# Will this change to a Trainium2 kernel pass its check?

The kernel runs 4 model parts in a row (falcon, t5enc, olmo, t5dec) on the 8 cores of one Trainium2 chip. It is written with Tile and Bass and kept as a source tree under src/, which a build step joins into one file. The check builds it, runs it in the instruction-level simulator with the race detector on, and compares the outputs with a reference. The source before the change passes.

## The change

~~~diff
--- a/src/common/plan.py
+++ b/src/common/plan.py
@@ -8,13 +8,14 @@
     ),
     "falcon.down": ((32, 201.875),),
     "t5enc.o": (
+        (8, 16),
         (28, 32), (56, 64), (84, 92),
         (139, 163),
         (192, 197),
         (201.875, TOP),
     ),
     "t5enc.g": (
-        (8, 16), (32, 56),
+        (32, 56),
         (64, 84), (163, 183),
         (183, 192), (197, 201.875),
     ),
--- a/src/olmo/attention.py
+++ b/src/olmo/attention.py
@@ -101,5 +101,5 @@
         ps = s.bank(banks[h], [P, P], F32, "mx")
         accumulate(nc, ps[:], ((s.v[r][:, h * E : (h + 1) * E], s.pts[i][h][:, r, :]) for r in range(i + 1)))
         affine(nc, engine, mt[:, h, :], ps[:])
-    s.ex.gather(f"mix{i}", s.mix_all[i][:].rearrange("p r h t -> p r (h t)"), flat(mt[:]), **BY_RANK)
+    s.ex.gather(f"mix{i}", s.mix_all[i].rearrange("p r h t -> p r (h t)"), flat(mt[:]), **BY_RANK)
 
--- a/src/olmo/ffn.py
+++ b/src/olmo/ffn.py
@@ -47,13 +47,13 @@
 def down_sum(s, ps, i, lo, ks):
     w = lambda k: s.wd[k // 2][:, k % 2, lo : lo + ps.shape[1]]
     pairs = [(s.hT[k][:, i * P : (i + 1) * P], w(k)) for k in ks]
-    accumulate(s.nc, ps[:], pairs, start=ks[0] == 0, stop=ks[-1] == FT - 1)
+    accumulate(s.nc, ps[:], pairs, start=0 in ks, stop=ks[-1] == FT - 1)
 def down_copy(s, ps, i, n, c=0):
     w = ps.shape[1]
     affine(s.nc, "dve" if (n + c) % 2 and i == 0 else "act", s.part[i][n][:, c * w : (c + 1) * w], ps[:])
 def down_late_last(s, i, ns, banks):
     ps = {n: s.bank(b, [P, 512], F32, "dn") for n, b in zip(ns, banks)}
-    for ks in (range(0, 4), range(4, 6), range(6, FT)):
+    for ks in ((4, 5, 0, 1), (2, 3), (6, 7)):
         for n in ns:
             down_sum(s, ps[n], i, n * 512, ks)
             if ks[-1] == FT - 1:
--- a/src/olmo/final.py
+++ b/src/olmo/final.py
@@ -1,4 +1,4 @@
-from src.common.base import ALU, F32, P, flat
+from src.common.base import ALU, F32, P
 from src.common.exchange import SPREAD
 from src.common.handover import Rows
 from src.common.norms import rsqrt_on_act, square_sum
@@ -30,7 +30,7 @@
     rsqrt_on_act(nc, st[:, 1:2], tot[:], D, EPS)
     v.scalar_tensor_tensor(out=out, in0=t, scalar=st[:, 1:2], in1=s.late[:, i, :], op0=ALU.mult, op1=ALU.add)
 def rows_for_all(s):
-    s.rows = Rows([flat(s.mix_all[0][:])], 1, D)
+    s.rows = Rows([s.rows_all], 1, D)
     s.ex.gather("rows0", s.rows[0], s.rows0[:], group="rows", **SPREAD)
 def store_rows_for_all(s):
     store_on_rank0(s, [(s.out[0:P, :], s.rows[0])])
--- a/src/olmo/kernel.py
+++ b/src/olmo/kernel.py
@@ -16,13 +16,14 @@
     DEPTH, State, down_loads, early_steps, gate_up_loads, landings, load_pool_library, load_wo, make_late_constants,
     spread_angles, spread_gains, tiles,
 )
+from src.t5enc.plan import spare_landings
 def make(program, before):
     s = State(program)
     take(s, before, "o")
     return s, early_steps(s, before)
 def queries_keys_values(s, before, tail):
     take_over(s, before, "g", (EARLY_HEAP, *HEAPS))
-    tiles(s, before.rows)
+    tiles(s, before.rows, spare_landings(before))
     s.ex.open(sets(tail.sets), landings(s, tail.landings))
     load_pool_library(s)
     s.nc.scalar.preload_act_table_set("natural_log_exp_and_others")
@@ -126,7 +127,7 @@
     for q, engine in enumerate(("act", "act", "dve", "dve")):
         y_part(s, 1, q, engine)
     tail("C4 C5 R4 R5")
-    s.stream.load(gate_up_loads(s, 4) + down_loads(s), after=s.sent, depth=DEPTH)
+    s.stream.load(gate_up_loads(s, 4) + down_loads(s, (0, 1, 3)), after=s.sent, depth=DEPTH)
     take(s, before, "d")
     early[0].act(None)
     s.x.own_rows(s, s.sbuf("xown", [P, NT, CW])[:], TOK)
--- a/src/olmo/oproj.py
+++ b/src/olmo/oproj.py
@@ -2,7 +2,7 @@
 from src.common.exchange import BY_RANK
 from src.common.norms import rsqrt_on_act, square_sum
 from src.common.psum import add_turned, affine
-from src.olmo.config import CW, D, EPS, H, KT, N_CORES, YC, YW
+from src.olmo.config import CW, D, EPS, H, KT, N_CORES, NT, YC, YW
 def o_project(s, i, banks):
     nc = s.nc
     ps = [s.bank(b, [P, P], F32, "y") for b in banks]
@@ -18,7 +18,8 @@
         d = slice((1 - c) * P, (2 - c) * P)
         nc.vector.tensor_tensor(out=yb[:, d], in0=ps[1 - c][:], in1=s.ga[:, d], op=ALU.mult)
     s.ys.append(ys)
-    s.ex.gather(f"y{i}", s.y_all[i][:], ys[:], group="y", **BY_RANK)
+    s.ex.broadcast(f"y{i}", s.y_all[i][:], ys[:], group="y", **BY_RANK)
+    s.ex.arrive(f"y{i}", hold=i == NT - 1)
 def x_part(s, i, qs, banks):
     for q, b in zip(qs, banks):
         ps = s.x2ps[i, q] = s.bank(b, [P, 4, P], F32, "x2")
--- a/src/olmo/plan.py
+++ b/src/olmo/plan.py
@@ -6,7 +6,7 @@
     **in_a_row(139, wg0=4096, wu0=4096, wg1=4096, wu1=4096, wg2=4096, wu2=4096),
     **in_a_row(64, wg3=4096, wu3=4096, wu4=4096, wg6=8192), "wg4": 84,
     **in_a_row(163, wg5=4096, wu5=4096, wu6=8192),
-    "wd0": 0, "wd1": 16, "wd2": 40, "wd3": 32,
+    "wd0": 0, "wd1": 16, "wd2": 8, "wd3": 32,
     **in_a_row(194, grow=1536, gm8=512, ang4=1024),
     **in_a_row(205.875, comb=544, sel4=32),
     **in_a_row(192, ones=256, rep8=256, zeros=256, junk=512),
@@ -15,7 +15,6 @@
     ),
     "late": 183,
     **in_a_row(197, part_all1_2=1024, part_all1_3=1024, gm=512, ysend0=544, ysend1=544, blk=512, fold=288),
-    "mix_all0": 8, "mix_all1": 12,
     **in_a_row(
         40, y_all0=4160, y_all1=4160, part_all0=4096, y_own0=544, y_own1=544,
         ssq_all=512, part_all1_0=1024, part_all1_1=1024,
--- a/src/olmo/tiles.py
+++ b/src/olmo/tiles.py
@@ -1,4 +1,4 @@
-from src.common.base import ALU, BF16, F32, P
+from src.common.base import ALU, BF16, F32, P, cut_in, flat
 from src.common.constants import ones_where
 from src.common.handover import Step, load_step
 from src.common.layer import Layer
@@ -35,15 +35,16 @@
     fold = s.sbuf("fold", [P, P + 8])
     g.memset(fold[:, :8], 0.0)
     ones_where(g, fold[:, 8:], [[-1, P]], 0, 8, range(0, P * N_CORES, P))
-def tiles(s, x):
+def tiles(s, x, mixed):
     s.x = x
     s.sbuf("ssq_all", [4 * N_CORES, P], F32)
-    s.mix_all = s.several("mix_all", NT, [P, N_CORES, H, P])
+    s.mix_all = [view.rearrange("p r (h t) -> p r h t", h=H) for view in mixed]
     s.y_all = s.several("y_all", NT, [P, N_CORES, YW], F32)
     s.y_own = s.several("y_own", NT, [P, YW], F32)
     s.sbuf("part_all0", [P, N_CORES, CW])
     s.part_all1 = s.several("part_all1_", 4, [P, 512])
-    s.out_all = s.mix_all[1][:].rearrange("p r h t -> p r (h t)")
+    s.rows_all, s.out_all = (flat(t[:]).bitcast(BF16)[:, 0:D] for t in s.y_all)
+    s.out_all = cut_in(s.out_all, N_CORES)
     s.sbuf("xT", [P, KT, T])
     s.sbuf("stat", [P, 4], F32)
     s.sbuf("rsc", [P, 4], F32)
@@ -57,15 +58,16 @@
         out=s.rsc[:, 0:1], in0=s.const.minus_half[:, 0:1], scalar1=1.0, scalar2=None, op0=ALU.mult
     )
 def landings(s, more):
-    shared = [s.ssq_all, *s.mix_all, *s.y_all, *s.y_own, s.part_all0, *s.part_all1]
+    shared = [s.ssq_all, *s.y_all, *s.y_own, s.part_all0, *s.part_all1]
     return [t[:] for t in shared] + more
 def early_steps(s, before):
-    s.w, s.wgu, s.wgu_tile = {}, {}, {}
+    s.w, s.wgu, s.wgu_tile, s.wd = {}, {}, {}, {}
     weights = [load_step(s, m, lambda m=m: attention_weights(s, m), 1.0, depth=DEPTH) for m in ("w_q", "w_k", "w_v")]
     return [
         *weights, load_step(s, "small", lambda: small_loads(s)), Step("constants", lambda _: make_constants(s)),
         load_step(s, "gate_up", lambda: gate_up_loads(s, 0), 2.0, depth=DEPTH),
         load_step(s, "gate_up_on", lambda: gate_up_loads(s, 1), 1.0, depth=DEPTH),
+        load_step(s, "down2", lambda: down_loads(s, (2,)), 1.0, depth=DEPTH),
     ]
 def small_loads(s):
     ins = s.ins
@@ -119,8 +121,8 @@
         for r in range(lo, hi):
             s.wgu[j, r], s.wgu_tile[j, r] = t[:, r - lo, :, :], t
     return loads
-def down_loads(s):
-    s.wd = s.several("wd", 4, [P, 2, D])
+def down_loads(s, qs):
+    s.wd |= {q: s.tile(f"wd{q}", [P, 2, D]) for q in qs}
     src = s.ins["w_down"].rearrange("(q p i) n -> p q (i n)", p=P, i=2)
-    return [Load(s.wd[q][:].rearrange("p i n -> p (i n)"), src[:, q, :], [s.wd[q][:]]) for q in range(4)]
+    return [Load(s.wd[q][:].rearrange("p i n -> p (i n)"), src[:, q, :], [s.wd[q][:]]) for q in qs]
 
--- a/src/t5dec/plan.py
+++ b/src/t5dec/plan.py
@@ -15,9 +15,9 @@
     "g_c_row": 179, "g_m_row": 179.5,
     **{f"memT{n}": at for n, at in enumerate((139, 143, 147, 151, 155, 159, 84, 88))},
     "hT": 16, "squares": 20,
-    "wco": 8,
-    "mix1_all": 116, "u1_all": 46, "mix2_all": 50, "u2_all": 26, "outg": 132, "rows1": 136, "rows2": 136.5,
-    "hid_all": 36,
+    "wco": 40,
+    "mix1_all": 116, "u1_all": 8, "mix2_all": 50, "u2_all": 26, "outg": 132, "rows1": 136, "rows2": 136.5,
+    "hid_all0": 12, "hid_all1": 14, "hid_all2": 36, "hid_all3": 38, "hid_all4": 54,
     "wg0": 92, "wu0": 97, "wg1": 102, "wu1": 56,
     "wg2": 163, "wu2": 168, "wg3": 173, "wu3": 178,
     **{f"wd{n}": at for n, at in enumerate((16, 18.5, 21, 23.5, 72, 74.5, 84, 86.5))},
@@ -26,7 +26,7 @@
     **{f"{name}{n}": 147 + 0.5 * (3 * n + i) for n in range(5) for i, name in enumerate(("gs", "gl", "us"))},
 })
 EARLY_HEAP = (32, 36)
-HEAPS = ((30, 32), (137, 139), (54, 56), (183, TOP))
+HEAPS = ((30, 32), (137, 139), (183, TOP))
 SETS = Block(
     ["mix1", "u1", "q1", *(f"mem{n}" for n in range(4)), "mix20", "mix21", "u20", "u21", "q2",
      *(f"h{n}" for n in range(5)), "out0", "out1", "near", "far"],
--- a/src/t5enc/plan.py
+++ b/src/t5enc/plan.py
@@ -58,6 +58,8 @@
     return e.block2("part", i - 1) if i < 4 else e.block3("part")
 def mix_view(e, i):
     return e.block("mix", i - 2) if i > 1 else e.mix01[:, i, :].rearrange("p (r f) -> p r f", r=8)
+def spare_landings(e):
+    return [e.block("part", 0), e.block2("part", 0)]
 def xy_view(e, i):
     return cut_in(e.xy[i][:], 8)
 def out_view(e, i):
@@ -80,6 +82,6 @@
     A8 M3 A9 N4 P10 P11 X1 M4 A10 A11 F0 N5 O2 O3 M5
 """
 FEED_FORWARD = """
-    F1 X2 F2 F3 X3 O4 O5 X4 F4 X5 G1 Z0 Z1 Z2 Z5 D0 T0 G2 C0 R0 Z3 D1 T1 G3 C1 R1 Z6 W0 D2 T2 G4 W1 Z4 G5
+    F1 X2 F2 F3 X3 O4 O5 X4 F4 X5 G1 Z0 Z1 Z2 Z5 D0 T0 G2 C0 R0 Z3 D1 T1 G3 C1 R1 Z6 W0 D2 T2 G4 W1 Z7 Z4 G5
 """
 
~~~

## Review

The change moves olmo landings mix_all, wd2 and t5dec tiles, and swaps a gather for broadcast plus arrive. In the second half of src/olmo/kernel.py, where do the y exchange and the down loads stand?

~~~text
$ cat -n src/olmo/kernel.py | sed -n '81,160p'
81	    scores(s, 1)
82	    row_max(s, 0, 0)
83	    row_max(s, 0, 1)
84	    exponents(s, 0, 0)
85	    exponents(s, 0, 1)
86	    row_max(s, 1, 0)
87	    project(s, s.vps[1], "w_v", 1, range(5, 11))
88	    s.keep_warm(1, 1)
89	    normalize(s, 0, 0)
90	    normalize(s, 0, 1)
91	    exponents(s, 1, 0)
92	    row_max(s, 1, 1)
93	    exponents(s, 1, 1)
94	    probs_T(s, 0, (4, 1))
95	    mix_heads(s, 0, (2, 3))
96	    project(s, s.vps[1], "w_v", 1, range(11, KT))
97	    s.nc.scalar.copy(s.v[1][:], s.vps[1][:])
98	    s.x2T = s.over("x2T", [P, KT, T], kib=0)
99	    s.keep_warm(1, 0)
100	    normalize(s, 1, 0)
101	    normalize(s, 1, 1)
102	    probs_T(s, 1, (4, 5))
103	    mix_heads(s, 1, (6, 7))
104	    make_late_constants(s)
105	def output_projection(s, tail):
106	    s.ys = []
107	    x_part(s, 0, range(4), (0, 1, 2, 3))
108	    tail("D4 C3", *lent(s, 4, 5))
109	    o_project(s, 0, (6, 7))
110	    o_project(s, 1, (4, 5))
111	    tail("D5", *lent(s, 6, 7))
112	    x_part(s, 1, range(4), (4, 5, 6, 7))
113	    s.sent = s.ex.settle("y")
114	    tail("T4 T5 R3")
115	def hidden(s, before, tail, early):
116	    take(s, before, "down")
117	    s.space.end_heap(*in_bytes(HEAPS[0])[0])
118	    s.space.more_heap(*in_bytes(LATE_HEAP))
119	    y_norm(s, 0)
120	    for q, engine in enumerate(("act", "act", "dve", "dve")):
121	        y_part(s, 0, q, engine)
122	    first, second = range(0, 4), range(4, 8)
123	    gate_up_open(s, first)
124	    gate_up(s, first, range(0, 6), slice(0, P))
125	    y_norm(s, 1)
126	    for q, engine in enumerate(("act", "act", "dve", "dve")):
127	        y_part(s, 1, q, engine)
128	    tail("C4 C5 R4 R5")
129	    s.stream.load(gate_up_loads(s, 4) + down_loads(s), after=s.sent, depth=DEPTH)
130	    take(s, before, "d")
131	    early[0].act(None)
132	    s.x.own_rows(s, s.sbuf("xown", [P, NT, CW])[:], TOK)
133	    gate_up(s, first, range(0, 6), slice(P, T))
134	    gate_up_open(s, second)
135	    gate_up(s, second, range(0, 6))
136	    gate_up(s, range(0, 8), range(6, 14))
137	    s.nc.scalar.preload_act_table_set("silu_and_others")
138	    finish_hidden(s, range(14, KT))
139	    for i in range(NT):
140	        s.ex.broadcast("part0", s.y_own[i][:], s.ys[i][:], group="parts", rearrange="R (S t) c -> S (t R) c")
141	def down_and_final(s, early, units, start):
142	    early[1].act(None)
143	    s.nc.scalar.preload_act_table_set("natural_log_exp_and_others")
144	    s.late = s.tile("late", [P, 4, CW], F32)
145	    s.part = [[s.over(f"part{i}_{n}", [P, 512], kib=12 + 4 * i + n) for n in range(4)] for i in range(NT)]
146	    s.sbuf("rows0", [P, CW])
147	    def send_part(n, name, cols=slice(0, 512)):
148	        into, rows = s.part_all1[n][:, cols], s.part[1][n][:, cols]
149	        s.ex.broadcast(name, into, rows, group="parts", rearrange="R (S t) f -> S (R t) f")
150	    s.own_ss = {}
151	    down_late_last(s, 0, (0, 1, 2), (0, 1, 2))
152	    for n in range(4):
153	        if n == 3:
154	            down(s, 0, n, (n,))
155	        for b in (2 * n, 2 * n + 1):
156	            cols = slice((b - 2 * n) * CW, (b - 2 * n + 1) * CW)
157	            rows = s.part[0][n][:, cols]
158	            s.ex.broadcast("part0", s.part_all0[b::8, :, :], rows, group="parts", rearrange="R (S t) c -> S t R c")
159	    s.ex.arrive("part0")
160	    for n in range(2):
~~~

The change swaps the gather of y for broadcast plus arrive with hold. How do gather, broadcast and arrive differ in src/common/exchange.py, and what does the hold argument do?

~~~text
$ cat -n src/common/exchange.py | sed -n '1,80p'
1	from contextlib import ExitStack
2	from concourse import bass
3	from src.common.base import CORES, ENG, WHOLE_CHIP
4	from src.common.ordering import note_own_send, skip_own_sends, skip_triggers
5	from src.common.routes import address, arms
6	BY_RANK = dict(repeat="R p f -> S p R f")
7	ROWS = dict(repeat="R p f -> S (R p) f")
8	SPREAD = dict(repeat="R (i j) f -> S (R i) (j f)", sizes={"i": 16, "j": 8})
9	class Block:
10	    def __init__(self, sets, groups=(), like=()):
11	        self.sets, self.groups, self.like = list(sets), list(groups), dict(like)
12	        assert len(set(self.sets)) == len(self.sets) and set(self.like) <= set(self.sets)
13	        self.slots = len(self.sets) - len(self.like) + len(self.groups)
14	class Set:
15	    def __init__(self, slot):
16	        self.slot, self.triggers = slot, []
17	        self.forget()
18	    def expect(self, count, into, ranks=range(CORES)):
19	        for rank in ranks:
20	            self.owed[rank] += count
21	            self.into[rank].append(into)
22	    def forget(self):
23	        self.owed, self.into = dict.fromkeys(range(CORES), 0), {r: [] for r in range(CORES)}
24	class Group:
25	    def __init__(self, slot):
26	        self.slot, self.due, self.sources = slot, dict.fromkeys(range(CORES), 0), {r: [] for r in range(CORES)}
27	    def note(self, rank, source, count):
28	        self.due[rank] += count
29	        self.sources[rank].append(source)
30	class Exchange:
31	    def __init__(self, tc):
32	        self.tc, self.nc, self.cc, self._open = tc, tc.nc, None, None
33	    def open(self, block, landings):
34	        assert self._open is None, "the block before is still open"
35	        self._open, landings = ExitStack(), list(landings)
36	        self.cc = self._open.enter_context(
37	            self.tc.collective(replica_groups=WHOLE_CHIP, sems=block.slots, shared_outs=landings)
38	        )
39	        free, self._sets = iter(self.cc.sems), {}
40	        for name in block.sets:
41	            shared = name in block.like
42	            self._sets[name] = Set(self._sets[block.like[name]].slot if shared else next(free))
43	        self._groups = {name: Group(next(free)) for name in block.groups}
44	    def close(self):
45	        for name in self._groups:
46	            self.settle(name)
47	        owing = [name for name, one in self._sets.items() if any(one.owed.values())]
48	        assert not owing, f"nobody awaits {owing}"
49	        self._open.close()
50	        self._open = None
51	    def broadcast(self, name, dst, src, *, group=None, **pattern):
52	        one, group = self._sets[name], group and self._groups[group]
53	        one.expect(self.cc.remote_dma_broadcast_einops(
54	            dst, src, remote_sem=one.slot, local_sem=group.slot if group else None, **pattern
55	        ), dst)
56	        one.triggers.append(self.cc.last_trigger.ins)
57	        note_own_send(self.tc, self.cc.last_trigger.ins)
58	        if group:
59	            for rank in range(CORES):
60	                group.note(rank, src, self.nc.gpsimd.remote_dma_broadcast_local_sem_inc)
61	    def arrive(self, name, into=None, hold=False):
62	        one = self._sets[name]
63	        owed, landed = set(one.owed.values()), one.into[0]
64	        assert len(owed) == 1, f"{name} brings the cores different counts: {one.owed}"
65	        one.forget()
66	        return self.cc.wait_inc(one.slot, *owed, acquire=landed if into is None else into, block_collective=hold)
67	    def arrive_on(self, rank, *names):
68	        for one in (self._sets[name] for name in names):
69	            self.cc.wait_inc(one.slot, one.owed[rank], acquire=one.into[rank])
70	    def forget(self, *names):
71	        for name in names:
72	            self._sets[name].forget()
73	    def gather(self, name, dst, src, **how):
74	        self.broadcast(name, dst, src, **how)
75	        return self.arrive(name)
76	    def skip_own(self, name, inst):
77	        skip_triggers(self.tc, inst.ins, self._sets[name].triggers)
78	    def send(self, name, moves, *, group=None, then=None, apart=False):
79	        group, plans = group and self._groups[group], {rank: moves(rank) for rank in range(CORES)}
80	        set_of = lambda rank: self._sets[name(rank) if callable(name) else name]
~~~

The lines showed that gather is broadcast followed by arrive, and that hold becomes block_collective of wait_inc in src/common/exchange.py line 66. Where does src/t5enc/plan.py place part and the lent views?

~~~text
$ cat -n src/t5enc/plan.py | sed -n '1,80p'
1	from src.common.arena import in_a_row, places, slots
2	from src.common.base import BF16, F32, P, cut_in
3	from src.common.exchange import Block
4	from src.t5enc.config import DC, KT_D, NT, N_NEXT, N_PB, N_PT, N_SN, SSQ_GROUPS, T
5	EARLY_HEAP, HEAP = (31, 32), (194, 201.875)
6	PLACES = places(dict(
7	    w_k=0, w_q=8, w_v=16, qt=28,
8	    w_d0=0, w_d1=16,
9	    xy=32,
10	    w_o=56, w_g=64, kt=84, xres=87, **in_a_row(90, mixq0=512, mixq1=512, mixt0=512, mixt1=512),
11	    mix01=92, hid=92,
12	    **in_a_row(92, res2=512, res3=512, res4=512, res5=512),
13	    block=100, block2=120, block3=132, scratch=139, w_u=163, bias=183, v=201.875,
14	    **in_a_row(
15	        183, gu0=512, gu1=512, gu2=512, gl0=256, gl1=256, gl2=256, rb2_0=512, rb2_1=512,
16	        outp0=512, outp1=512, sst0=512, sst1=512, res0=512, res1=512,
17	    ),
18	))
19	BLOCK, BLOCK2, BLOCK3, SCRATCH = 20 * 1024, 12 * 1024, 7 * 1024, 24 * 1024
20	IN_BLOCK = dict(
21	    mix=(slots(0, NT - 2, 4096), [8, 2 * P], BF16),
22	    xt=((0,), [KT_D // 2, T], BF16),
23	    pout=(slots(0, 2, 4096), [8, DC], BF16),
24	    half=((8192,), [4, DC], F32),
25	    part=((12288, 16384), [8, DC], BF16),
26	    rb=((12288,), [T], F32),
27	    xs=((16384,), [NT, DC], BF16),
28	)
29	IN_BLOCK2 = dict(
30	    xt=((0,), [KT_D // 2, T], BF16),
31	    part=(slots(0, 3, 4096), [8, DC], BF16),
32	)
33	IN_BLOCK3 = dict(
34	    part=((0,), [8, DC], BF16),
35	    xyraw=((4096,), [2, T], BF16),
36	)
37	_PB = N_SN * T * 4
38	_PT = _PB + N_PB * T * 2
39	IN_SCRATCH = dict(
40	    sn=(slots(0, N_SN, T * 4), [T], F32),
41	    pb=(slots(_PB, N_PB, T * 2), [NT, P], BF16),
42	    pt=(slots(_PT, N_PT, T * 2), [NT, P], BF16),
43	    junk=((_PT,), [8 * DC], BF16),
44	)
45	START_BANKS = (5, 6, 7, 0, 1, 2, 3, 4)
46	PT_BANKS, O_BANK, FREE_BANK, SCORE_BANKS = (0, 1), 2, 3, (4, 6)
47	HAND_OVER_BANKS = (4, 5, 6, 7, 3)
48	KINDS = dict(mix=NT, xy=NT, part=3, out=2, ssq=len(SSQ_GROUPS))
49	SETS = Block([(kind, i) for kind, n in KINDS.items() for i in range(n)])
50	TAIL_SETS = [(kind, i) for kind in ("part", "out") for i in range(KINDS[kind], NT)]
51	def landings(e):
52	    return in_blocks(e) + [t[:] for t in (e.mix01, *e.xy, *e.ssq)]
53	def in_blocks(e):
54	    return [e.xs[:, NT - 1, DC - 16 :], e.xt[1][:, 0, 0:16], e.xyraw[:, 0, 0:16]]
55	def part_view(e, i):
56	    if i in (0, NT - 1):
57	        return e.block("part", 1 if i == 0 else 0)
58	    return e.block2("part", i - 1) if i < 4 else e.block3("part")
59	def mix_view(e, i):
60	    return e.block("mix", i - 2) if i > 1 else e.mix01[:, i, :].rearrange("p (r f) -> p r f", r=8)
61	def xy_view(e, i):
62	    return cut_in(e.xy[i][:], 8)
63	def out_view(e, i):
64	    return xy_view(e, i) if i < N_NEXT else part_view(e, i - 2)
65	def ssq_group(i):
66	    return next(n for n, group in enumerate(SSQ_GROUPS) if i in group)
67	def ssq_view(e, i):
68	    n = ssq_group(i)
69	    view = e.ssq[n][:].rearrange("p (r k c) -> p r k c", r=8, c=32)
70	    return view[:, :, SSQ_GROUPS[n].index(i), :]
71	START = """
72	    T0 U0 B1 T1 U1 B1 K0 T2 R0 K1 E R1 U2 E T3 K2 R2 E U3 T4 K3 R3 U4 E T5 K4 R4 K5 E U5
73	    R5 E Q0 V0
74	"""
75	ATTENTION = """
76	    L0 S0 Q2 S1 Q1 P0 V5 S2 V1 P1 V4 S3 V3 P2 S4 V2 L1 P3 S5 A0 Q3 A1 N0 P4 M0 A2 P5 S6 Q4 S7 A3 N1
77	    Q5 P6 M1 S8 A4 Y0 P7 Y3 A5 S9 N2 O0 P8 A6 X0 S10 H1 A7 M2 N3 P9 S11 O1
78	"""
79	HAND_OVER = """
80	    A8 M3 A9 N4 P10 P11 X1 M4 A10 A11 F0 N5 O2 O3 M5
~~~

The change adds Z7 to the FEED_FORWARD order of src/t5enc/plan.py. What does the Z letter run in src/t5enc/kernel.py?

~~~text
$ cat -n src/t5enc/kernel.py | sed -n '1,80p'
1	from src.common.base import P
2	from src.common.constants import ones_where
3	from src.common.handover import take, take_over
4	from src.common.ordering import run_script
5	from src.common.psum import idle
6	from src.common.sections import Relay
7	from src.t5enc.attention import attend, mix, normalize, scores, softmax, transpose_p
8	from src.t5enc.config import KT_D, NF, NT
9	from src.t5enc.ffn import combine, down, ffn_unit, ffn_up, send_out, send_partials, store_out
10	from src.t5enc.plan import (
11	    ATTENTION, FEED_FORWARD, FREE_BANK, HAND_OVER, HAND_OVER_BANKS, O_BANK, PT_BANKS, SCORE_BANKS, SETS, START,
12	    START_BANKS, TAIL_SETS, in_blocks, landings,
13	)
14	from src.t5enc.project import first_k, project_qk, project_v, row_broadcast, row_stats, scale_qk, transpose_x
15	from src.t5enc.tiles import (
16	    Encoder, constants, early_steps, early_tiles, ffn_tiles, landing_tiles, load_down, load_rest, tiles,
17	)
18	from src.t5enc.wo import ffn_columns, ffn_row, ffn_row_on_pool, ffn_stats, project_o, residual_t, send_xy
19	def make(program, before):
20	    e = Encoder(program)
21	    take(e, before, "up")
22	    early_tiles(e)
23	    return e, early_steps(e)
24	def attention(e, before):
25	    take_over(e, before, "down")
26	    tiles(e, before.rows)
27	    e.relay = Relay(e.tc, "ffn", ("sum", "scale", "gate", "product"))
28	    banks = e.eight_banks()
29	    e.use_banks([banks[n] for n in START_BANKS])
30	    constants(e)
31	    e.x.own_columns(e, e.xs)
32	    load_rest(e)
33	    start(e)
34	    landing_tiles(e)
35	    for ssq in e.ssq:
36	        e.nc.gpsimd.memset(ssq[:], 0.0)
37	    ones_where(e.nc.gpsimd, e.flip[:], [[1, P]], 1 - P, 1)
38	    e.ex.open(SETS, landings(e))
39	    e.pt_bank = [e.bank(n, [P, 512], name="pt") for n in PT_BANKS]
40	    e.o_bank = e.bank(O_BANK, [P, 512], name="o")
41	    e.use_banks([e.bank(FREE_BANK, [P, 512], name="free")])
42	    e.s = [e.bank(n, [P, 1024], name="s") for n in SCORE_BANKS]
43	    run_script(ATTENTION, attention_steps(e))
44	def feed_forward(e, early):
45	    e.last_matmul = None
46	    ffn_tiles(e)
47	    banks = e.eight_banks()
48	    e.pt_bank, e.o_bank = [banks[n] for n in PT_BANKS], banks[O_BANK]
49	    steps = {**attention_steps(e), **feed_forward_steps(e), "Z": lambda n: early[n].act(e.last_matmul)}
50	    e.use_banks([banks[n] for n in HAND_OVER_BANKS])
51	    run_script(HAND_OVER, steps)
52	    e.use_banks(banks)
53	    run_script(FEED_FORWARD, steps)
54	    e.ex.close()
55	class Tail:
56	    sets = TAIL_SETS
57	    def __init__(self, e):
58	        self.e, self.steps, self.landings = e, feed_forward_steps(e), in_blocks(e)
59	    def __call__(self, script, *banks):
60	        self.e.use_banks(banks)
61	        run_script(script, self.steps)
62	def start(e):
63	    evacs, first = [], []
64	    def project_k(i):
65	        if i == 0:
66	            first.extend(e.next_bank() for _ in range(2))
67	            first_k(e, first, 0, KT_D // 2)
68	        elif i == 1:
69	            first_k(e, first, KT_D // 2, KT_D)
70	            evacs.extend(lambda n=n, bank=bank: scale_qk(e, 1, n, bank) for n, bank in enumerate(first))
71	        else:
72	            evacs.append(project_qk(e, 1, i))
73	    run_script(START, {
74	        "B": lambda n: idle(e.nc, e.next_bank()[:], e.const.ident, n),
75	        "T": lambda i: transpose_x(e, i),
76	        "U": lambda i: row_stats(e, i),
77	        "R": lambda i: row_broadcast(e, e.split[:, 2 * i : 2 * i + 2], e.rb[:, i * P : (i + 1) * P]),
78	        "K": project_k,
79	        "E": lambda: evacs.pop(0)(),
80	        "Q": lambda i: project_qk(e, 0, i)(),
~~~

The lines of src/t5enc/plan.py put part 5 in block part 0, part 1 in block2 part 0, and the out views from N_NEXT on in part views shifted by two. What do D, C, T, R and W send, await and read in src/t5enc/ffn.py?

~~~text
$ cat -n src/t5enc/ffn.py | sed -n '1,77p'
1	from src.common.base import ACTF, ALU, P, cut_in, flat
2	from src.common.exchange import BY_RANK
3	from src.common.psum import accumulate, add_turned, affine, product, times_row
4	from src.common.routes import rows_to_rank0, store_on_rank0
5	from src.common.sections import gated_tiles
6	from src.common.stream import cut
7	from src.t5enc.config import DC, NF, NT, N_NEXT
8	from src.t5enc.plan import out_view, part_view, ssq_group, xy_view
9	from src.t5enc.wo import ffn_columns
10	def ffn_up(e, i, j):
11	    nc, bank = e.nc, e.next_bank()
12	    gate_and_up(e, bank, i, j)
13	    n = NF * i + j
14	    gu, g = e.gu[n % 3], e.gl[n % 3]
15	    def activate():
16	        times_row(nc, cut_in(gu[:], 2), cut_in(bank[:, 0 : 2 * P], 2), e.rb2[i % 2][:])
17	        nc.scalar.activation(out=g[:], in_=gu[:, 0:P], func=ACTF.Gelu_apprx_tanh)
18	    def gate():
19	        nc.vector.tensor_tensor(hid_column(e, i, j), g[:], gu[:, P : 2 * P], ALU.mult)
20	    return activate, gate
21	def gate_and_up(e, bank, i, j):
22	    xy = xy_view(e, i).rearrange("p r (m t) -> p (r m) t", m=2)
23	    for half, w in ((0, e.w_g), (1, e.w_u)):
24	        last = product(e.nc, bank[:, half * P : (half + 1) * P], w[:, :, j * P : (j + 1) * P], xy)
25	    return last
26	def hid_column(e, i, j):
27	    return e.hid[i][:, j * P : (j + 1) * P]
28	def ffn_unit(e, i):
29	    nc, banks = e.nc, [e.next_bank() for _ in range(NF)]
30	    done = {
31	        ("sum", NF): [e.w_g, e.w_u, e.xy[i]],
32	        ("scale", NF): [*banks, e.rb2[i % 2]],
33	        ("gate", NF): [],
34	        ("product", NF): [*e.gu, *e.gl, e.hid[i]],
35	    }
36	    if i + 1 < NT:
37	        done["product", 3] = [e.ssq[ssq_group(i + 1)], e.sst[(i + 1) % 2]]
38	    gu, gl = lambda j: e.gu[j % 3], lambda j: e.gl[j % 3]
39	    with e.relay.section(done):
40	        gated_tiles(
41	            e.relay, nc, NF, 3,
42	            products=lambda j: gate_and_up(e, banks[j], i, j),
43	            scale=lambda j: times_row(nc, cut_in(gu(j)[:], 2), cut_in(banks[j][:, 0 : 2 * P], 2), e.rb2[i % 2][:]),
44	            activate=lambda j: nc.scalar.activation(out=gl(j)[:], in_=gu(j)[:, 0:P], func=ACTF.Gelu_apprx_tanh),
45	            multiply=lambda j: nc.vector.tensor_tensor(hid_column(e, i, j), gl(j)[:], gu(j)[:, P : 2 * P], ALU.mult),
46	            beside=lambda j: ffn_columns(e, i + 1) if j == 3 and i + 1 < NT else None,
47	        )
48	def down(e, i):
49	    nc, out, bank = e.nc, flat(e.block("pout", i)), e.next_bank()
50	    residual = [e.xyraw[:, m, i * P : (i + 1) * P] for m in range(2)]
51	    add_turned(nc, cut_in(bank[:, 0:DC], 2), residual, e.const.ident[:], True, True)
52	    e.res[i] = e.tile(f"res{i}", [P, DC])
53	    affine(nc, "act", e.res[i][:], bank[:, 0:DC])
54	    for n in range(4):
55	        bank, cols = e.next_bank(), slice(512 * n, 512 * n + 512)
56	        pairs = ((hid_column(e, i, k), e.w_d[k][:, cols]) for k in range(NF))
57	        e.last_matmul = accumulate(nc, bank[:], pairs)
58	        affine(nc, "dve" if n == 3 else "act", out[:, cols], bank[:])
59	def send_partials(e, i):
60	    e.ex.broadcast(("part", i), part_view(e, i), e.block("pout", i), rearrange="R p S f -> S p R f")
61	    e.ex.arrive(("part", i))
62	def combine(e, i):
63	    part, half = part_view(e, i), e.block("half")
64	    add = lambda out, a, b: e.nc.vector.tensor_tensor(out, a, b, ALU.add)
65	    e.arrived = add(half, part[:, 0:4, :], part[:, 4:8, :])
66	    add(half[:, 0:2, :], half[:, 0:2, :], half[:, 2:4, :])
67	    add(half[:, 0, :], half[:, 0, :], half[:, 1, :])
68	    add(own_rows(e, i), half[:, 0, :], e.res[i][:])
69	def own_rows(e, i):
70	    return e.outp[i % 2][:] if i < N_NEXT else out_view(e, i)[:, 0, :]
71	def send_out(e, i):
72	    if i < N_NEXT:
73	        e.ex.gather(("out", i), out_view(e, i), own_rows(e, i), **BY_RANK)
74	    else:
75	        rows_to_rank0(e.ex, ("out", i), own_rows(e, i), lambda r: out_view(e, i)[:, r, :])
76	def store_out(e, i):
77	    store_on_rank0(e, cut(e.out[i * P : (i + 1) * P, :], flat(out_view(e, i)), 1024))
~~~

The lines of src/t5enc/kernel.py up to 80 showed Z as early[n].act after the last matmul. Which functions stand behind D, C, T, R and W in the second half?

~~~text
$ cat -n src/t5enc/kernel.py | sed -n '80,134p'
80	        "Q": lambda i: project_qk(e, 0, i)(),
81	        "V": lambda b: project_v(e, b)(),
82	    })
83	def attention_steps(e):
84	    def unit(u):
85	        scores(e, u)
86	        softmax(e, u)
87	    return {
88	        "S": unit,
89	        "P": lambda u: transpose_p(e, u),
90	        "A": lambda u: attend(e, u),
91	        "N": lambda i: normalize(e, i),
92	        "M": lambda i: mix(e, i),
93	        "H": lambda i: e.ex.arrive(("mix", i), hold=True),
94	        "Y": lambda i: residual_t(e, i),
95	        "V": lambda b: project_v(e, b)(),
96	        "Q": lambda i: project_qk(e, 0, i)(),
97	        "O": lambda i: project_o(e, i),
98	        "X": lambda i: send_xy(e, i),
99	        "L": lambda n: load_down(e, n),
100	    }
101	def feed_forward_steps(e):
102	    later = [lambda: None]
103	    def up(j):
104	        if j == 0:
105	            ffn_columns(e, 0)
106	            ffn_stats(e, 0)
107	        activate, gate = ffn_up(e, 0, j)
108	        if j == 0:
109	            ffn_row(e, 0)
110	        later.pop()()
111	        activate()
112	        later.append(gate)
113	        if j == 2:
114	            ffn_columns(e, 1)
115	            ffn_stats(e, 1)
116	        if j == NF - 1:
117	            later.pop()()
118	    def unit(i):
119	        if i == 1:
120	            ffn_row(e, i)
121	        ffn_unit(e, i)
122	        if i + 1 < NT:
123	            ffn_stats(e, i + 1)
124	        if i + 1 < NT:
125	            ffn_row_on_pool(e, i + 1)
126	    return {
127	        "F": up,
128	        "G": unit,
129	        "D": lambda i: down(e, i),
130	        "T": lambda i: send_partials(e, i),
131	        "C": lambda i: combine(e, i),
132	        "R": lambda i: send_out(e, i),
133	        "W": lambda i: store_out(e, i),
134	    }
~~~

The lines of src/olmo/kernel.py showed x_part before tail D4 C3 and o_project after it. Who reads mix_all and y_all in src/olmo/oproj.py, and on which engine?

~~~text
$ cat -n src/olmo/oproj.py | sed -n '1,53p'
1	from src.common.base import ALU, AX, BF16, F32, P
2	from src.common.exchange import BY_RANK
3	from src.common.norms import rsqrt_on_act, square_sum
4	from src.common.psum import add_turned, affine
5	from src.olmo.config import CW, D, EPS, H, KT, N_CORES, YC, YW
6	def o_project(s, i, banks):
7	    nc = s.nc
8	    ps = [s.bank(b, [P, P], F32, "y") for b in banks]
9	    for k in range(KT):
10	        for c in range(2):
11	            w = s.wo[:, k, c * P : (c + 1) * P]
12	            nc.tensor.matmul(ps[c][:], s.mix_all[i][:, k // H, k % H, :], w, start=k == 0, stop=k == KT - 1)
13	    ys = s.sbuf(f"ysend{i}", [P, YW], F32)
14	    yb = ys[:, 0:YC].bitcast(BF16)
15	    junk = s.tile("junk", [P, P])
16	    for c in range(2):
17	        square_sum(nc, junk[:], ps[c][:], ys[:, YC + c : YC + c + 1])
18	        d = slice((1 - c) * P, (2 - c) * P)
19	        nc.vector.tensor_tensor(out=yb[:, d], in0=ps[1 - c][:], in1=s.ga[:, d], op=ALU.mult)
20	    s.ys.append(ys)
21	    s.ex.gather(f"y{i}", s.y_all[i][:], ys[:], group="y", **BY_RANK)
22	def x_part(s, i, qs, banks):
23	    for q, b in zip(qs, banks):
24	        ps = s.x2ps[i, q] = s.bank(b, [P, 4, P], F32, "x2")
25	        blocks = [s.x[i][:, r * CW + h : (r + 1) * CW : 2] for r in (2 * q, 2 * q + 1) for h in range(2)]
26	        add_turned(s.nc, ps, blocks, s.const.ident[:], True, False)
27	def y_norm(s, i):
28	    v = s.nc.vector
29	    ya = s.y_all[i]
30	    st = s.tile(f"n2_{i}", [P, 2], F32)
31	    first = v.tensor_reduce(out=st[:, 0:1], in_=ya[:, :, YC:YW], axis=AX.XY, op=ALU.add)
32	    rsqrt_on_act(s.nc, st[:, 1:2], st[:, 0:1], D, EPS)
33	    yn = s.yn[i] = s.over(f"yn{i}", [P, N_CORES, CW], kib=12 + 4 * i)
34	    for q in range(4):
35	        rr = slice(2 * q, 2 * q + 2)
36	        affine(s.nc, "dve", yn[:, rr, :], ya[:, rr, 0:YC].bitcast(BF16), st[:, 1:2])
37	    return first
38	def y_part(s, i, q, engine):
39	    ps = s.x2ps[i, q]
40	    blocks = [s.yn[i][:, r, h:CW:2] for r in (2 * q, 2 * q + 1) for h in range(2)]
41	    add_turned(s.nc, ps, blocks, s.const.ident[:], False, True)
42	    affine(s.nc, engine, s.x2T[:, 4 * q : 4 * q + 4, i * P : (i + 1) * P], ps[:])
43	def own_sums(s, i, bank):
44	    ps = s.own_ss[i] = s.bank(bank, [P, 1], F32, "oss")
45	    for c in range(YC, YW):
46	        s.nc.tensor.matmul(ps[:], s.blk[:], s.y_own[i][:, c : c + 1], start=c == YC, stop=c == YW - 1)
47	def own_rows(s, i):
48	    yo = s.y_own[i]
49	    ss = s.tile(f"oss{i}", [P, 1], F32)
50	    rsqrt_on_act(s.nc, ss[:], s.own_ss[i][:], D, EPS)
51	    s.nc.vector.scalar_tensor_tensor(
52	        out=s.late[:, i, :], in0=yo[:, 0:YC].bitcast(BF16), scalar=ss[:], in1=s.xown[:, i, :], op0=ALU.mult, op1=ALU.add
53	    )
~~~

The lines of src/common/exchange.py passed hold to wait_inc as block_collective. Where in lib/concourse are wait_inc, block_collective and shared_outs defined?

~~~text
$ grep -rnE 'block_collective|shared_outs|def wait_inc' lib/concourse
(library or docs, not printed)
~~~

The lines of src/t5enc/ffn.py show that combine for i of N_NEXT or more writes slot 0 of out_view, and src/olmo/kernel.py runs C3 before the second o_project. Hazards: overwrite of block2 part 0 by C3, block part 0 by T5, peers' landings against C1, wd2 at 8, t5dec heap, hold on y1. What are N_NEXT, NT and DC?

~~~text
$ grep -rnE 'N_NEXT|\bNT\b.*=|\bDC\b.*=|NF\b.*=|N_SN' src/t5enc/config.py
3:NT = T // P
5:DC = D // CORES
8:NF = FC // P
12:N_SN, N_PB, N_PT = 2, 4, 8
15:N_NEXT = 2
~~~

The grep in lib/ pointed to lib/concourse/tile.py lines 716 to 806 for wait_inc. What does block_collective make Pool do, and what does the default form leave unexecuted?

~~~text
$ cat -n lib/concourse/tile.py | sed -n '727,806p'
(library or docs, not printed)
~~~

N_NEXT is 2, so src/t5enc/plan.py lines 55 to 64 put out view 3 on block2 part 0, bytes of the lent mix_all 1; C3 fires. The lines of src/olmo/kernel.py showed mix_heads called for i 0 before the last v projection and for i 1 at the end of attention. How does src/olmo/attention.py gather the mix, and on which engine is it copied?

~~~text
$ cat -n src/olmo/attention.py | sed -n '88,104p'
88	    eng = s.nc.gpsimd if (i, h) == (0, 0) else s.nc.vector
89	    weight = st[:, 4 + h : 5 + h]
90	    eng.tensor_scalar(out=s.pn[i][:, h, :], in0=s.pr[i][:, h, :], scalar1=weight, scalar2=None, op0=ALU.mult)
91	def probs_T(s, i, banks):
92	    nr = i + 1
93	    s.pts[i] = s.several(f"pts{i}", H, [P, nr, P])
94	    for h in range(H):
95	        pt = s.bank(banks[h], [P, nr, P], BF16, "pt")
96	        blocks = [s.pn[i][:, h, r * P : (r + 1) * P] for r in range(nr)]
97	        turned(s.nc, pt[:], blocks, s.const.ident[:], s.pts[i][h][:])
98	def mix_heads(s, i, banks):
99	    nc, mt = s.nc, s.sbuf(f"mixT{i}", [P, H, P])
100	    for h, engine in enumerate(("act", "dve")):
101	        ps = s.bank(banks[h], [P, P], F32, "mx")
102	        accumulate(nc, ps[:], ((s.v[r][:, h * E : (h + 1) * E], s.pts[i][h][:, r, :]) for r in range(i + 1)))
103	        affine(nc, engine, mt[:, h, :], ps[:])
104	    s.ex.gather(f"mix{i}", s.mix_all[i][:].rearrange("p r h t -> p r (h t)"), flat(mt[:]), **BY_RANK)
~~~

The lines of src/olmo/kernel.py left the order between layers open. In which order does src/main.py run the layers' make and their later stages?

~~~text
$ cat -n src/main.py | sed -n '1,36p'
1	from src.common.layer import Program
2	from src.falcon import config as falcon_config
3	from src.falcon import kernel as falcon
4	from src.olmo import config as olmo_config
5	from src.olmo import kernel as olmo
6	from src.t5dec import config as t5dec_config
7	from src.t5dec import kernel as t5dec
8	from src.t5enc import config as t5enc_config
9	from src.t5enc import kernel as t5enc
10	def input_shard_spec():
11	    layers = {
12	        "falcon": falcon_config.input_shard_spec(), "t5enc": t5enc_config.input_shard_spec(),
13	        "olmo": olmo_config.input_shard_spec(), "t5dec": t5dec_config.input_shard_spec(),
14	    }
15	    return {f"{name}_{key}": axes for name, spec in layers.items() for key, axes in spec.items()}
16	def tile_stack_falcon_t5_olmo_t5dec_kernel(tc, ins, outs):
17	    with tc.sbuf_pool(name="arena", bufs=1) as sbuf, tc.psum_pool(name="banks", bufs=1) as psum, tc.manual_schedule():
18	        run(Program(tc, ins, outs, sbuf, psum))
19	def run(program):
20	    a = falcon.make(program)
21	    falcon.attend_and_up(a)
22	    b, early = t5enc.make(program, a)
23	    falcon.down(a, early)
24	    t5enc.attention(b, a)
25	    c, early = olmo.make(program, b)
26	    t5enc.feed_forward(b, early)
27	    tail = t5enc.Tail(b)
28	    olmo.queries_keys_values(c, b, tail)
29	    olmo.attention(c)
30	    olmo.output_projection(c, tail)
31	    d, early = t5dec.make(program, c)
32	    olmo.hidden(c, b, tail, early)
33	    olmo.down_and_final(c, early, lambda order: t5dec.early_units(d, c, order), lambda: t5dec.start(d, c))
34	    t5dec.self_attention(d, c, lambda: olmo.last_rows(c))
35	    t5dec.cross(d)
36	    t5dec.feed_forward(d, tail)
~~~

src/main.py showed the layer order. The 2 KB taken off the t5dec heap were not summed against its users. C3 comes before the second o_project. What does the check report for the changed kernel?

## Verdict

1. The change moves mix_all onto t5enc's block part 0 and block2 part 0, puts wd2 at 8, and makes the y1 wait execute. Before, src/olmo/plan.py gave mix_all 8 to 16.
2. Weightiest: src/t5enc/plan.py lines 55 to 64 with N_NEXT 2 give out_view 3 = part_view 1 = block2 part 0, now mix_all[1]. C3 (src/t5enc/ffn.py lines 62 to 70) writes its slot 0. src/olmo/kernel.py gathers mix1 at line 103, runs C3 at 108, and o_project 1 at 110 reads slot 0 at k 0 and 1 (src/olmo/oproj.py line 12). The acquire in wait_inc orders C3 after the landing, and the same tile orders the read after C3: no race, wrong contents. Fires.
3. T5 lands in block part 0, over mix0: it follows the executed y1 wait, hence every core's o_project. Closed; T5 is no part of y1, so no deadlock seen.
4. wd2: Z7 follows olmo.make, which takes 8 to 16; the k order 4, 5, 0, 1 starts on its first product. Closed.
5. The t5dec heap loses 54 to 56: not summed, open. Early mix landings against peers' old reads: open.

Forecast: wrong values.

## The check

~~~text
tile_stack_falcon_t5_olmo_t5dec.py: 49 modules, 3485 lines
Relative error of output 0 in the simulator: 4.741e-03
Relative error of output 1 in the simulator: 6.382e-03
Relative error of output 2 in the simulator: 2.805e-01
Relative error of output 3 in the simulator: 8.189e-03
E   AssertionError: relative error 2.804945e-01 > 2e-2 in output 2
E   assert 0.28049450917217916 < 0.02
1 failed
~~~

## Finding the cause

The run answered that the changed kernel yields wrong values: output 2 has relative error 2.805e-01 and the other three stay under 2e-2, with no race reported. The patch moves C3 behind the second o_project and ahead of D5. Does output 2 then match the reference?

The message names output 2, with relative error 2.804945e-01 against 2e-2. spare_landings in src/t5enc/plan.py lends block2 part 0 as mix_all[1]. With N_NEXT 2, out_view(e, 3) is part_view(e, 1), which is that same view. In src/olmo/kernel.py the gather of mix1 is issued by line 104, then tail("D4 C3") at line 109 lets combine write own_rows(e, 3), slot 0 of the view, and o_project(s, 1) at line 111 takes slot 0 as its first two k blocks (src/olmo/oproj.py line 12). The product thus multiplies encoder output rows with wo. The waits order the landing, the overwrite and the read, so no race appears. The second entry of the spare_landings return line set it off.

~~~diff
--- a/src/olmo/kernel.py
+++ b/src/olmo/kernel.py
@@ -106,10 +106,10 @@
 def output_projection(s, tail):
     s.ys = []
     x_part(s, 0, range(4), (0, 1, 2, 3))
-    tail("D4 C3", *lent(s, 4, 5))
+    tail("D4", *lent(s, 4, 5))
     o_project(s, 0, (6, 7))
     o_project(s, 1, (4, 5))
-    tail("D5", *lent(s, 6, 7))
+    tail("C3 D5", *lent(s, 6, 7))
     x_part(s, 1, range(4), (4, 5, 6, 7))
     s.sent = s.ex.settle("y")
     tail("T4 T5 R3")
~~~

The check likely passes: o_project 1 reads mix1 before C3 overwrites slot 0, C3 still precedes D5 on DVE and R3 in program order, and output 2 likely falls below 2e-2 while outputs 0, 1 and 3 stay near their present errors.

~~~text
tile_stack_falcon_t5_olmo_t5dec.py: 49 modules, 3485 lines
Relative error of output 0 in the simulator: 4.741e-03
Relative error of output 1 in the simulator: 6.382e-03
Relative error of output 2 in the simulator: 7.222e-03
Relative error of output 3 in the simulator: 8.189e-03
1 passed
~~~

The fix was run again with one part left out at a time (lines of the changed kernel):
- src/olmo/kernel.py:109: needed; without it: E   AssertionError: relative error 2.804945e-01 > 2e-2 in output 2
- src/olmo/kernel.py:112: needed; without it: E   concourse.bass_interp.WorkerRaceCondition: Worker process crashed during simulation: 1 (exit code 1)

## Why

The change lends block2 part 0 of t5enc to olmo as mix_all[1] (spare_landings in src/t5enc/plan.py). With N_NEXT 2, out_view(e, 3) is part_view(e, 1), the same bytes. In src/olmo/kernel.py, tail("D4 C3") stood between the gather of mix1 and o_project(s, 1), so combine wrote slot 0 of that view before the product took slot 0 as its first two k blocks. The changed kernel failed on output 2 with relative error 2.805e-01; with C3 behind o_project(s, 1), ahead of D5, it was 7.222e-03 and the check passed. With the patch at line 109 left out, 2.804945e-01 returned.

C3 ahead of o_project(s, 1) passed in the source before the change, where mix_all1 had its own place at 12; on shared bytes that order failed, and C3 after that product passed.

Read before the verdict: src/olmo/kernel.py:81-160, src/common/exchange.py:1-80, src/t5enc/plan.py:1-80, src/t5enc/kernel.py:1-80, src/t5enc/ffn.py:1-77, src/t5enc/kernel.py:80-134, src/olmo/oproj.py:1-53, lib/concourse/tile.py:727-806, src/olmo/attention.py:88-104, src/main.py:1-36.
